# Will this change to a Trainium2 kernel pass its check?

The kernel runs 3 model parts in a row (opt350, modernb, gemma1b) on the 8 cores of one Trainium2 chip. It is written with Tile and Bass and kept as a source tree under src/, which a build step joins into one file. The check builds it, runs it in the instruction-level simulator with the race detector on, and compares the outputs with a reference. The source before the change passes.

## The change

~~~diff
--- a/src/gemma1b/layer.py
+++ b/src/gemma1b/layer.py
@@ -13,8 +13,9 @@
 from src.modernb import plan as modernb_plan
 Exp = mybir.ActivationFunctionType.Exp
 Gelu = mybir.ActivationFunctionType.Gelu_apprx_tanh
-def keys(cx, g, s, after):
-    g.staged[s] = cx.stream.load(*plan.cache(cx, "k", s, g.kst[s][:]), after=after)
+def keys(cx, g, s, lo, hi, after=()):
+    dst, src = plan.cache(cx, "k", s, g.kst[s][:])
+    g.staged[s] = g.staged.get(s, []) + cx.stream.load(dst[:, lo:hi], src[:, lo:hi], after=after)
 def values(cx, g, s, after=()):
     g.values.append(cx.stream.load(*plan.cache(cx, "v", s, g.v[:, s, 0:17, :]), after=after))
 def turn_waiting(cx, g):
@@ -23,20 +24,21 @@
     for lanes in ((cx.act, cx.act), (cx.act, cx.act), (cx.act, cx.act), (cx.act,)):
         cache.turn_keys(cx, g, *lanes)
 def key_weights(cx, g, m, t, sent):
-    m.w.update(cx.stream.run(modernb_plan.loads(cx, m, 3), after=[sent]))
+    modernb_plan.load(cx, m, 3, [sent])
     g.w.update(cx.stream.run(plan.projections(cx, g, ("wk", "wv")), after=[t.up_free], cond=cx.sp.pid == 0))
-    m.w.update(cx.stream.run(modernb_plan.down_load(cx, m, 0)))
 def first_values(cx, g):
     with section(cx, "gemma1b_values"):
         cache.clear_values(cx, g)
         values(cx, g, 0, g.keys_turned)
 def attention_weights(cx, g, m, t, sent):
-    m.w.update(cx.stream.run(modernb_plan.down_load(cx, m, 1), after=[sent]))
+    modernb_plan.load(cx, m, 4, [sent])
     g.w.update(cx.stream.run(plan.projections(cx, g, ("wq",)), after=[t.down_free], cond=cx.sp.pid == 0))
     values(cx, g, 1)
     g.w["wo"] = cx.stream.load(*plan.rows(cx, "w_o", g.wo[:]), after=[m.kv_used])
-def mlp_weights(cx, g, m):
-    g.w.update(cx.stream.run(plan.mlp_out(cx, g), after=[m.q_used, m.heads_free]))
+def mlp_weights(cx, g, half, after):
+    dst, src = plan.mlp_out(cx, g)
+    cut = slice(4 * half, 4 * half + 4)
+    g.w["wdown"] = g.w.get("wdown", []) + cx.stream.load(dst[:, cut], src[:, cut], after=after)
 def last_weights(cx, g, m, sent):
     cx.stream.limit, cx.stream.size = LIGHT
     g.w.update(cx.stream.run(plan.mlp_in(cx, g, ("wgate", "wup")), after=[sent, m.up_free]))
@@ -62,7 +64,7 @@
         value = new_value(cx, g, v, [])
         mix = att.weigh(cx, g, r, duo, shifted, [value, *g.values])
         load_table(cx, Gelu)
-        project(cx, g, g.w, [mix])
+        mlp_weights(cx, g, 1, [project(cx, g, g.w, [mix])])
 def feed(cx, g):
     with section(cx, "gemma1b_mlp"):
         down(cx, g, g.w, [hidden(cx, g, g.w)])
--- a/src/gemma1b/plan.py
+++ b/src/gemma1b/plan.py
@@ -95,5 +95,5 @@
         cx.sp.eng.dma_start(out=t.gain4[32 * q:32 * q + 32, :], in_=src).then_inc(cx.gain_sem, 16)
     t.gain_in = (cx.gain_sem, 64)
 def mlp_out(cx, t):
-    return {"wdown": (t.wdown[:], cx.ins["gemma1b_w_down"][:, :].rearrange("(a p) n -> p a n", p=108))}
+    return t.wdown[:], cx.ins["gemma1b_w_down"][:, :].rearrange("(a p) n -> p a n", p=108)
 
--- a/src/modernb/layer.py
+++ b/src/modernb/layer.py
@@ -9,12 +9,12 @@
 from src.modernb.project import add_heads, open_sum, second_norm
 Gelu = mybir.ActivationFunctionType.Gelu_apprx_tanh
 def begin(cx, m):
-    m.w.update(cx.stream.run(plan.loads(cx, m, 0)))
+    plan.load(cx, m, 0)
     m.edge = cx.mem.place("m_edge", "act", 30 * 1024, [128, 512])
     m.tables = bands.load_turns(cx, m)
     m.built = bands.build(cx, m, m.edge)
     cx.dve.tick(cx.dve.eng.memset(m.v[:, :, :, 64:65], 1.0))
-def constants(cx, m, first, loads):
+def constants(cx, m, first, then, loads):
     with section(cx, "modernb_constants", cx.sp):
         mark = first()
         cx.read_pids(cx.sp)
@@ -23,11 +23,12 @@
         cx.marks["vcols"] = turn_vectors(cx, cx.later_vec, cx.side.take(cx.pe), N_FIRST, N_ROWS)
         cx.side.credit = [cx.marks["vcols"]]
         loads(mark)
+        then()
 def slots(cx, m):
     with section(cx, "modernb_slots"):
         bands.clear_slots(cx, m)
 def weights(cx, m, batch, after):
-    m.w.update(cx.stream.run(plan.loads(cx, m, batch), after=after))
+    plan.load(cx, m, batch, after)
 def keys(cx, m, y0, ready, meanwhile):
     with section(cx, "modernb_keys"):
         r, duo = cx.ring.take(cx.pe)
--- a/src/modernb/mlp.py
+++ b/src/modernb/mlp.py
@@ -29,7 +29,7 @@
     pe, dve = cx.pe, cx.dve
     for m in range(HT):
         if m in (0, 5):
-            pe.see(w[f"wdown{m // 5}"], ready[m // 5])
+            pe.see(w["wdown"], ready[m // 5])
         for c in range(KT):
             last = pe.eng.matmul(acc[:, c * OWN:(c + 1) * OWN], lhsT=t.wdown[:, m, c * 128:(c + 1) * 128],
                                  rhs=t.hidT[:, m, :], start=False, stop=m == HT - 1 and c == KT - 1, skip_group_check=True)
--- a/src/modernb/plan.py
+++ b/src/modernb/plan.py
@@ -57,14 +57,11 @@
     t.yT = m.place("m_yT", "act", 29152, [128, KT, OWN])
     m.expose(*t.kv, t.first, t.last, t.mine, t.y1)
     return t
-def rows(cx, t, names):
-    return {n: (getattr(t, n)[:], cx.ins[f"modernb_w_{n[1:]}"][:, :].rearrange("(j p) n -> p j n", p=128)) for n in names}
-BATCHES = (("wk",), ("wv", "wq"), ("wo", "wgate"), ("wup",))
-DOWN = ((0, 5), (5, HT))
-def loads(cx, t, batch):
-    return rows(cx, t, BATCHES[batch])
-def down_load(cx, t, part):
-    lo, hi = DOWN[part]
-    src = cx.ins["modernb_w_down"][:, :].rearrange("(j p) n -> p j n", p=128)
-    return {f"wdown{part}": (t.wdown[:, lo:hi, :], src[:, lo:hi, :])}
+BATCHES = ((("wk", 0, 3),), (("wk", 3, 6), ("wv", 0, 6), ("wq", 0, 6)), (("wgate", 0, 6), ("wo", 0, 3)),
+           (("wo", 3, 6), ("wup", 0, 6)), (("wdown", 0, 9),))
+def load(cx, t, batch, after=()):
+    for name, lo, hi in BATCHES[batch]:
+        src = cx.ins[f"modernb_w_{name[1:]}"][:, :].rearrange("(j p) n -> p j n", p=128)
+        t.w[name] = t.w.get(name, []) + cx.stream.load(getattr(t, name)[:, lo:hi, :], src[:, lo:hi, :], after)
+        after = ()
 
--- a/src/opt350/layer.py
+++ b/src/opt350/layer.py
@@ -9,7 +9,7 @@
 from src.opt350.ffn import add_peers, down, down_turned, hidden, own_base
 from src.opt350.project import first_norm, open_projection, out_projection
 from src.opt350.second_norm import rest as norm_rest
-from src.opt350.second_norm import second_norm
+from src.opt350.second_norm import second_norm, spread_rows
 def begin(cx, t):
     cx.read_pids(cx.dve)
     t.loaded = cx.stream.run(plan.qkv_loads(cx, t))
@@ -30,6 +30,8 @@
 def open_project(cx, t):
     t.open = cx.ring.take(cx.pe)
     return open_projection(cx, t, t.w, t.open[1])
+def spread_gains(cx, t):
+    spread_rows(cx, t)
 def project(cx, t):
     with section(cx, "opt350_project"):
         r, acc = t.open
--- a/src/opt350/plan.py
+++ b/src/opt350/plan.py
@@ -28,6 +28,7 @@
     t.mask_t = m.place("o_mask_t", "act", 28 * K + 512, [128, 2, 128])
     t.pick = m.place("o_pick", "act", 29 * K, [128, 2, 128])
     t.gm = m.place("o_gm", "const", 3072, [OWN + 1, 2, D])
+    t.gmrow = m.place("o_gmrow", "act", 25312, [65, D])
     t.heads = m.place("o_heads", "act", 21696, [128, KT, OWN])
     t.xown = m.place("o_xown", "act", 23232, [OWN, D])
     t.xn = m.place("o_xn", "act", 0, [OWN, D])
@@ -48,13 +49,10 @@
     w = {n: (getattr(t, n)[:], ins[f"opt350_w_{n[1]}"][:, :].rearrange("(p j) n -> p j n", j=KT)) for n in ("wq", "wk", "wv")}
     return {"x0": x["x0"], "x1": x["x1"], **w, **x}
 def small_loads(cx, t):
-    ins = cx.ins
-    wide = lambda name: ins[name][:].unsqueeze(0).to_broadcast([OWN, D])
+    row = lambda name: cx.ins[f"opt350_{name}"][:].unsqueeze(0)
     return {
-        "rows0": (t.gm[OWN:OWN + 1, 0, :], ins["opt350_b_o"][:].unsqueeze(0)),
-        "rows1": (t.gm[OWN:OWN + 1, 1, :], ins["opt350_b_down"][:].unsqueeze(0)),
-        "gm0": (t.gm[0:OWN, 0, :], wide("opt350_g_m")),
-        "gm1": (t.gm[0:OWN, 1, :], wide("opt350_b_m")),
+        "rows0": (t.gm[OWN:OWN + 1, 0, :], row("b_o")), "rows1": (t.gm[OWN:OWN + 1, 1, :], row("b_down")),
+        "gm0": (t.gmrow[0:1, :], row("g_m")), "gm1": (t.gmrow[64:65, :], row("b_m")),
     }
 def load_own(cx, t):
     cx.read_pids(cx.pool)
--- a/src/opt350/second_norm.py
+++ b/src/opt350/second_norm.py
@@ -1,5 +1,21 @@
 from src.common.norm import Stats, affine_rows, row_stats
 from src.opt350.config import EPS, OWN
+def spread_rows(cx, t):
+    pe = cx.pe
+    r, spare = cx.ring.take(pe)
+    for i, duo, lane in ((0, spare, cx.act), (1, cx.side.take(pe), cx.dve)):
+        pe.see(t.w[f"gm{i}"])
+        row = slice(64 * i, 64 * i + 1)
+        for n in (0, 1):
+            cut = slice(n * 512, (n + 1) * 512)
+            last = pe.eng.matmul(duo[0:OWN, cut], lhsT=cx.ones[row, 0:OWN], rhs=t.gmrow[row, cut], start=True, stop=True)
+        lane.see(pe.tick(last))
+        copy = lane.eng.copy if lane is cx.act else lane.eng.tensor_copy
+        mark = lane.tick(copy(t.gm[0:OWN, i, :], duo[0:OWN, :]))
+        if i == 0:
+            cx.ring.give(r, mark)
+            cx.dve.see(mark)
+    cx.side.credit = [mark]
 def second_norm(cx, t, acc, marks):
     st = Stats(cx.stat, OWN, 2)
     halves = [acc[0:OWN, 0:512], acc[0:OWN, 512:1024]]
--- a/src/schedule.py
+++ b/src/schedule.py
@@ -39,13 +39,14 @@
             opt.heads(cx, t)
     tokens = [[flat(t.x1P[:, d, 4 * h:4 * h + 4, :]) for d in range(3)] for h in (0, 1)]
     with exchange.four(cx, tokens[0] + tokens[1]) as peers:
-        modernb.constants(cx, m, lambda: opt.open_project(cx, t), lambda sent: (
-            modernb.weights(cx, m, 1, [sent]), gemma.keys(cx, g, 0, [t.east_free])))
+        modernb.constants(cx, m, lambda: opt.open_project(cx, t), lambda: opt.spread_gains(cx, t), lambda sent: (
+            modernb.weights(cx, m, 1, [sent]), gemma.keys(cx, g, 0, 0, 8, [t.east_free])))
         opt.project(cx, t)
         for h in (0, 1):
             peers.send(tokens[h], [flat(t.x1T[:, 4 * h:4 * h + 4, :])] * 3, h == 1)
     with exchange.four(cx, [flat(x) for half in t.part_in for x in half]) as peers:
-        opt.up_own(cx, t, lambda sent: (gemma.keys(cx, g, 1, [sent, t.wo_free]), modernb.weights(cx, m, 2, [])))
+        opt.up_own(cx, t, lambda sent: (gemma.keys(cx, g, 0, 8, 17, [sent]), gemma.keys(cx, g, 1, 0, 17, [t.wo_free]),
+                                        modernb.weights(cx, m, 2, [])))
         opt.peers(cx, t)
         peers.send([flat(x) for x in t.part_in[0]], [flat(x) for x in t.part_out[0]], False)
         opt.peers_rest(cx, t)
@@ -65,7 +66,7 @@
     modernb.attention(cx, m, acc)
     store(cx, outs[0], t.y0, y0_in, 96, 0, 48)
     with exchange.from_zero(cx, g.got[:], [g.pack[:, r, :] for r in range(8)]):
-        modernb.feed(cx, m, acc, lambda: gemma.small(cx, g), lambda: gemma.mlp_weights(cx, g, m))
+        modernb.feed(cx, m, acc, lambda: gemma.small(cx, g), lambda: gemma.mlp_weights(cx, g, 0, [m.q_used, m.heads_free]))
         gemma.tokens(cx, g, m)
     with exchange.to_zero(cx, slots(y1_in, 48), [m.y1[:]], long=True):
         modernb.out(cx, m, acc)
~~~

## Review

The change moves loads in src/schedule.py, adds the o_gmrow tile at act offset 25312 in src/opt350/plan.py, and adds spread_rows in src/opt350/second_norm.py. Which neighbours does src/opt350/plan.py place near that offset, and which loads does small_loads feed?

~~~text
$ cat -n src/opt350/plan.py | sed -n '1,80p'
1	from types import SimpleNamespace
2	from concourse import bass
3	from src.common.arena import BF, F32, K
4	from src.opt350.config import BLK, D, HT, KT, OWN, TOK
5	def place(cx):
6	    m = cx.mem
7	    t = SimpleNamespace()
8	    t.x = m.place("o_x", "east", 0, [128, BLK, D])
9	    t.xT = m.place("o_xT", "east", 12 * K, [128, KT, TOK])
10	    t.wq = m.place("o_wq", "east", 24 * K, [128, KT, 128])
11	    t.wk = m.place("o_wk", "east", 26 * K, [128, KT, 128])
12	    t.wv = m.place("o_wv", "east", 28 * K, [128, KT, 128])
13	    t.wo = m.place("o_wo", "mid", 0, [128, KT, D])
14	    cx.up = m.place("up", "up", 0, [128, 16 * K])
15	    t.wup = cx.up[:, 0:8 * K].rearrange("p (j c) -> p j c", j=KT)
16	    t.wdown = cx.up[:, 8 * K:16 * K].rearrange("p (j c) -> p j c", j=HT)
17	    t.qT = m.place("o_qT", "act", 0, [128, TOK])
18	    t.kT = m.place("o_kT", "act", 1536, [128, TOK])
19	    t.v = m.place("o_v", "act", 3072, [128, BLK, 2, 65])
20	    t.pT = m.place("o_pT", "act", 4672, [128, 2, 2688])
21	    t.peak = m.place("o_peak", "act", 15424, [128, 16], F32)
22	    t.shift = m.place("o_shift", "act", 15488, [128, BLK, 128])
23	    t.aug = m.place("o_aug", "act", 17024, [128, TOK])
24	    t.mix = m.place("o_mix", "act", 18560, [128, BLK, 2, 64])
25	    t.rsum = m.place("o_rsum", "act", 20096, [128, BLK, 2], F32)
26	    t.mixT = m.place("o_mixT", "act", 20160, [128, TOK])
27	    t.mask_s = m.place("o_mask_s", "act", 28 * K, [128, 2, 128])
28	    t.mask_t = m.place("o_mask_t", "act", 28 * K + 512, [128, 2, 128])
29	    t.pick = m.place("o_pick", "act", 29 * K, [128, 2, 128])
30	    t.gm = m.place("o_gm", "const", 3072, [OWN + 1, 2, D])
31	    t.heads = m.place("o_heads", "act", 21696, [128, KT, OWN])
32	    t.xown = m.place("o_xown", "act", 23232, [OWN, D])
33	    t.xn = m.place("o_xn", "act", 0, [OWN, D])
34	    t.x1T = m.place("o_x1T", "act", 2 * K, [128, KT, OWN])
35	    t.x1P = m.place("o_x1P", "act", 3584, [128, 3, KT, OWN])
36	    t.hidT = m.place("o_hidT", "act", 8448, [128, HT, 4 * OWN])
37	    t.y0 = m.place("o_y0", "eastmid", 44544, [OWN, D])
38	    t.part_out = [[m.place(f"o_part_out{h}{d}", "act", 17408 + 768 * (3 * h + d), [128, 4, OWN]) for d in range(3)]
39	                  for h in (0, 1)]
40	    t.part_in = [[m.place(f"o_part_in{h}{d}", "act", 23552 + 768 * (3 * h + d), [128, 4, OWN]) for d in range(3)]
41	                 for h in (0, 1)]
42	    t.tmp = m.place("o_tmp", "act", 3584, [OWN, D], F32)
43	    m.expose(t.mixT, t.heads, t.x1T, t.x1P, t.y0, *t.part_out[0], *t.part_out[1], *t.part_in[0], *t.part_in[1])
44	    return t
45	def qkv_loads(cx, t):
46	    ins = cx.ins
47	    x = {f"x{b}": (t.x[:, b, :], ins["opt350_x"][b * 128:(b + 1) * 128, :]) for b in range(BLK)}
48	    w = {n: (getattr(t, n)[:], ins[f"opt350_w_{n[1]}"][:, :].rearrange("(p j) n -> p j n", j=KT)) for n in ("wq", "wk", "wv")}
49	    return {"x0": x["x0"], "x1": x["x1"], **w, **x}
50	def small_loads(cx, t):
51	    ins = cx.ins
52	    wide = lambda name: ins[name][:].unsqueeze(0).to_broadcast([OWN, D])
53	    return {
54	        "rows0": (t.gm[OWN:OWN + 1, 0, :], ins["opt350_b_o"][:].unsqueeze(0)),
55	        "rows1": (t.gm[OWN:OWN + 1, 1, :], ins["opt350_b_down"][:].unsqueeze(0)),
56	        "gm0": (t.gm[0:OWN, 0, :], wide("opt350_g_m")),
57	        "gm1": (t.gm[0:OWN, 1, :], wide("opt350_b_m")),
58	    }
59	def load_own(cx, t):
60	    cx.read_pids(cx.pool)
61	    src = cx.ins["opt350_x"][bass.ds(cx.pool.pid * OWN, OWN), :]
62	    cx.pool.eng.dma_start(out=t.xown[:], in_=src).then_inc(cx.own_sem, 16)
63	    return (cx.own_sem, 16)
64	def out_load(cx, t):
65	    return {"wo": (t.wo[:], cx.ins["opt350_w_o"][:, :].rearrange("(j p) n -> p j n", p=128))}
66	def up_loads(cx, t, lo, hi):
67	    w = cx.ins["opt350_w_up"][:, :].rearrange("(j p) n -> p j n", p=128)
68	    return {f"wup{c}": (t.wup[:, :, c * 512:(c + 1) * 512], w[:, :, c * 512:(c + 1) * 512]) for c in range(lo, hi)}
69	def down_loads(cx, t):
70	    w = cx.ins["opt350_w_down"][:, :].rearrange("(j p) n -> p j n", p=128)
71	    return {f"wdown{c}": (t.wdown[:, c * 4:(c + 1) * 4, :], w[:, c * 4:(c + 1) * 4, :]) for c in range(2)}
~~~

The file places o_xown at act 23232 and six o_part_in tiles from act 23552 in steps of 768, so o_gmrow at 25312 lies among the o_part_in tiles, which are exposed to peers. In what order does src/schedule.py run the steps?

~~~text
$ cat -n src/schedule.py | sed -n '1,80p'
1	from src.common import exchange
2	from src.common.arena import F32
3	from src.common.consts import build_consts32, place_consts
4	from src.common.core import Core
5	from src.common.rings import Side
6	from src.common.section import section
7	from src.gemma1b import layer as gemma
8	from src.gemma1b import plan as gemma_plan
9	from src.modernb import layer as modernb
10	from src.modernb import plan as modernb_plan
11	from src.opt350 import layer as opt
12	from src.opt350 import plan as opt_plan
13	def slots(tile, rows):
14	    return [[tile[rows * (r // 4):rows * (r // 4) + rows, r % 4, :]] for r in range(7)]
15	def store(cx, out, own, tile, rows, lo, hi):
16	    nc, n = cx.nc, hi - lo
17	    nc.sync.dma_start(out=out[lo:hi, :], in_=own[lo:hi, :])
18	    theirs = out[rows:8 * rows, :].rearrange("(r p) f -> p r f", p=rows)[lo:hi]
19	    for at, first, ranks in ((0, 0, 4), (n, 4, 3)):
20	        nc.sync.dma_start(out=theirs[:, first:first + ranks], in_=tile[at:at + n, 0:ranks, :], cond=cx.sp.pid == 0)
21	def run(tc, ins, outs):
22	    nc = tc.nc
23	    cx = Core(tc, ins, outs)
24	    cx.side = Side(cx.duos[3])
25	    cx.stat = cx.mem.place("stat", "const", 7168, [128, 64], F32)
26	    place_consts(cx)
27	    t, m, g = opt_plan.place(cx), modernb_plan.place(cx), gemma_plan.place(cx)
28	    y0_in = cx.mem.place("y0_in", "eastmid", 17408, [96, 4, 1024])
29	    y1_in = cx.mem.place("y1_in", "west", 36864, [96, 4, 768])
30	    cx.mem.expose(y0_in, y1_in)
31	    acc = cx.duos[3]
32	    flat = lambda x: x[:, :, :].rearrange("p a c -> p (a c)")
33	    with exchange.alltoall(cx, t.heads[:], t.mixT[:], "R p (S c) -> S p R c"):
34	        with section(cx, "opt350_heads"):
35	            opt.begin(cx, t)
36	            modernb.begin(cx, m)
37	            gemma_plan.load_gain(cx, g)
38	            build_consts32(cx)
39	            opt.heads(cx, t)
40	    tokens = [[flat(t.x1P[:, d, 4 * h:4 * h + 4, :]) for d in range(3)] for h in (0, 1)]
41	    with exchange.four(cx, tokens[0] + tokens[1]) as peers:
42	        modernb.constants(cx, m, lambda: opt.open_project(cx, t), lambda sent: (
43	            modernb.weights(cx, m, 1, [sent]), gemma.keys(cx, g, 0, [t.east_free])))
44	        opt.project(cx, t)
45	        for h in (0, 1):
46	            peers.send(tokens[h], [flat(t.x1T[:, 4 * h:4 * h + 4, :])] * 3, h == 1)
47	    with exchange.four(cx, [flat(x) for half in t.part_in for x in half]) as peers:
48	        opt.up_own(cx, t, lambda sent: (gemma.keys(cx, g, 1, [sent, t.wo_free]), modernb.weights(cx, m, 2, [])))
49	        opt.peers(cx, t)
50	        peers.send([flat(x) for x in t.part_in[0]], [flat(x) for x in t.part_out[0]], False)
51	        opt.peers_rest(cx, t)
52	        peers.send([flat(x) for x in t.part_in[1]], [flat(x) for x in t.part_out[1]], True)
53	        modernb.slots(cx, m)
54	    pieces = lambda x: [flat(x[:, 6 * h:6 * h + 6, :]) for h in (0, 1)]
55	    links = {-2: ([flat(m.kv[0])], [flat(m.last)]), -1: (pieces(m.kv[1]), pieces(m.mine)),
56	             1: (pieces(m.kv[2]), pieces(m.mine)), 2: ([flat(m.kv[3])], [flat(m.first)])}
57	    with exchange.neighbours(cx, links):
58	        opt.down_own(cx, t, lambda sent: gemma.key_weights(cx, g, m, t, sent), lambda: gemma.turn_waiting(cx, g),
59	                     lambda: gemma.turn_norming(cx, g))
60	        gemma.first_values(cx, g)
61	        modernb.keys(cx, m, t.y0, t.y0_marks, lambda: opt.rest(cx, t))
62	    with exchange.to_zero(cx, slots(y0_in, 48), [t.y0[0:48, :]], long=True):
63	        modernb.queries(cx, m, lambda sent: gemma.attention_weights(cx, g, m, t, sent))
64	        modernb.windows(cx, m, acc)
65	    modernb.attention(cx, m, acc)
66	    store(cx, outs[0], t.y0, y0_in, 96, 0, 48)
67	    with exchange.from_zero(cx, g.got[:], [g.pack[:, r, :] for r in range(8)]):
68	        modernb.feed(cx, m, acc, lambda: gemma.small(cx, g), lambda: gemma.mlp_weights(cx, g, m))
69	        gemma.tokens(cx, g, m)
70	    with exchange.to_zero(cx, slots(y1_in, 48), [m.y1[:]], long=True):
71	        modernb.out(cx, m, acc)
72	    x2 = g.x2[:].rearrange("p j c -> p (j c)")
73	    with exchange.gather(cx, g.x2all[:].rearrange("p r j c -> p r (j c)"), x2, "R p c -> S p R c"):
74	        gemma.attention(cx, g)
75	    store(cx, outs[1], m.y1, y1_in, 48, 0, 48)
76	    with exchange.to_zero(cx, slots(y0_in, 48), [t.y0[48:96, :]], long=True, last=True):
77	        pass
78	    quarter = [slice(288 * q, 288 * q + 288) for q in range(4)]
79	    with exchange.to_zero(cx, [[g.parts[16 * r:16 * r + 16, cut] for cut in quarter] for r in range(1, 8)],
80	                          [g.part_out[32 * q:32 * q + 16, :] for q in range(4)], last=True):
~~~

Placement showed o_gmrow overlapping o_part_in in the act region by address, with the order not yet known. What does the file that drives the opt350 steps start?

~~~text
$ cat -n src/opt350/layer.py | sed -n '1,80p'
1	from src.common.consts import FIRST_VECTORS, LATER_VECTORS, build_consts, load_vectors
2	from src.common.section import section
3	from src.common.stream import FULL
4	from src.common.ahead import warm
5	from src.opt350 import plan
6	from src.opt350.attention import attention
7	from src.opt350.config import OWN
8	from src.opt350.causal import build_masks
9	from src.opt350.ffn import add_peers, down, down_turned, hidden, own_base
10	from src.opt350.project import first_norm, open_projection, out_projection
11	from src.opt350.second_norm import rest as norm_rest
12	from src.opt350.second_norm import second_norm
13	def begin(cx, t):
14	    cx.read_pids(cx.dve)
15	    t.loaded = cx.stream.run(plan.qkv_loads(cx, t))
16	    cx.stream.limit, cx.stream.size = FULL
17	    t.w = cx.stream.run({**plan.small_loads(cx, t), **plan.out_load(cx, t), **plan.up_loads(cx, t, 0, 1)})
18	    cx.later_vec = load_vectors(cx, cx.sp, LATER_VECTORS)
19	    t.w.update(cx.stream.run({**plan.up_loads(cx, t, 1, 2), **plan.down_loads(cx, t)}))
20	    build_consts(cx)
21	    t.masks = build_masks(cx, t)
22	    t.w["xown"] = plan.load_own(cx, t)
23	    t.vec = load_vectors(cx, cx.act, FIRST_VECTORS)
24	    dve = cx.dve
25	    dve.tick(dve.eng.memset(t.shift[:], 0.0))
26	    t.ones = dve.tick(dve.eng.memset(t.v[:, :, :, 64:65], 1.0))
27	def heads(cx, t):
28	    warm(cx, 10)
29	    attention(cx, t)
30	def open_project(cx, t):
31	    t.open = cx.ring.take(cx.pe)
32	    return open_projection(cx, t, t.w, t.open[1])
33	def project(cx, t):
34	    with section(cx, "opt350_project"):
35	        r, acc = t.open
36	        marks = out_projection(cx, t, t.w, acc)
37	        t.wo_free = marks[-1]
38	        warm(cx, 6, cx.side.take(cx.pe))
39	        s, duo = cx.ring.take(cx.pe)
40	        t.x1 = first_norm(cx, t, acc, marks, duo)
41	        cx.ring.give(r, t.scaled[0], t.scaled[1])
42	        cx.ring.give(s, *t.x1)
43	def up_own(cx, t, loads):
44	    with section(cx, "opt350_up_own", cx.sp, by_lanes=[t.hidT]):
45	        cx.pe.see(*t.x1)
46	        t.hid_own = hidden(cx, t, t.w, t.x1T[:], 0, 1, [])
47	        loads(t.hid_own[0])
48	def peers(cx, t):
49	    with section(cx, "opt350_peers", by_lanes=[t.hidT]):
50	        t.hid_peers = hidden(cx, t, t.w, t.x1P[:].rearrange("p d j c -> p j d c"), 1, 3, [])
51	        t.up_free = cx.pe.last()
52	        down_turned(cx, t, t.w, 0, t.hid_peers)
53	def peers_rest(cx, t):
54	    with section(cx, "opt350_peers_rest", by_lanes=[t.hidT]):
55	        down_turned(cx, t, t.w, 1, t.hid_peers)
56	def down_own(cx, t, loads, waiting, norming):
57	    acc = cx.duos[3]
58	    with section(cx, "opt350_down_own", by_lanes=[t.hidT, t.y0]):
59	        loads(own_base(cx, t, acc, t.w))
60	        t.down_free = down(cx, t, t.w, acc, t.hid_own)
61	        waiting()
62	        marks = add_peers(cx, t, acc)
63	        norming()
64	        warm(cx, 12)
65	        second_norm(cx, t, acc, marks)
66	def rest(cx, t):
67	    norm_rest(cx, t)
~~~

The order printed is opt.begin, then constants, opt.project, and the exchange that takes the o_part_in tiles as its slots. Hazards now named are o_gmrow against o_part_in and o_xown, the ring credits, and the lost waits on key and down loads. How does constants take its callbacks?

~~~text
$ cat -n src/modernb/layer.py | sed -n '1,80p'
1	from concourse import mybir
2	from src.common.consts import N_FIRST, N_ROWS, turn_vectors
3	from src.common.section import section
4	from src.common.ahead import load_table
5	from src.modernb import bands, mlp, plan, qkv, scores, window
6	from src.modernb.enter import enter
7	from src.modernb.mix import mix
8	from src.modernb.probs import close_probs, open_probs
9	from src.modernb.project import add_heads, open_sum, second_norm
10	Gelu = mybir.ActivationFunctionType.Gelu_apprx_tanh
11	def begin(cx, m):
12	    m.w.update(cx.stream.run(plan.loads(cx, m, 0)))
13	    m.edge = cx.mem.place("m_edge", "act", 30 * 1024, [128, 512])
14	    m.tables = bands.load_turns(cx, m)
15	    m.built = bands.build(cx, m, m.edge)
16	    cx.dve.tick(cx.dve.eng.memset(m.v[:, :, :, 64:65], 1.0))
17	def constants(cx, m, first, loads):
18	    with section(cx, "modernb_constants", cx.sp):
19	        mark = first()
20	        cx.read_pids(cx.sp)
21	        r, duo = cx.ring.take(cx.pe)
22	        cx.ring.give(r, bands.finish(cx, m, m.edge, m.built, m.tables, duo))
23	        cx.marks["vcols"] = turn_vectors(cx, cx.later_vec, cx.side.take(cx.pe), N_FIRST, N_ROWS)
24	        cx.side.credit = [cx.marks["vcols"]]
25	        loads(mark)
26	def slots(cx, m):
27	    with section(cx, "modernb_slots"):
28	        bands.clear_slots(cx, m)
29	def weights(cx, m, batch, after):
30	    m.w.update(cx.stream.run(plan.loads(cx, m, batch), after=after))
31	def keys(cx, m, y0, ready, meanwhile):
32	    with section(cx, "modernb_keys"):
33	        r, duo = cx.ring.take(cx.pe)
34	        mark = enter(cx, m, y0, ready, duo)
35	        cx.ring.give(r, mark, m.xT_mark)
36	        meanwhile()
37	        m.kv_used = qkv.keys_values(cx, m, m.w, [mark], [])
38	def queries(cx, m, loads):
39	    with section(cx, "modernb_queries"):
40	        m.q_mark = qkv.queries(cx, m, m.w)
41	        loads(m.q_used)
42	def windows(cx, m, acc):
43	    with section(cx, "modernb_windows"):
44	        m.pad = cx.pool.tick(cx.pool.eng.memset(m.pT[:, 1152:1216], 0.0))
45	        m.opened = scores.open_scores(cx, m, [])
46	        open_sum(cx, m, acc, [])
47	        m.kv_free = [window.cut(cx, cx.dve, m, 0, 6), window.cut(cx, cx.act, m, 6, 6)]
48	def attention(cx, m, acc):
49	    with section(cx, "modernb_attention"):
50	        scores.close_scores(cx, m, m.opened, [m.kv_free[0], m.q_mark])
51	        scores.lower(cx, m)
52	        v = window.values(cx, m, [m.kv_free[1]])
53	        probs = open_probs(cx, m, [])
54	        aug = scores.shift(cx, m)
55	        p = close_probs(cx, m, probs, aug)
56	        load_table(cx, Gelu)
57	        mixT = mix(cx, m, [*p, *v, m.pad])
58	        m.heads_free = add_heads(cx, m, m.w, acc, [mixT])
59	        m.h2_mark = second_norm(cx, m, acc, m.heads_free)
60	def feed(cx, m, acc, first, loads):
61	    with section(cx, "modernb_mlp"):
62	        first()
63	        hid = mlp.gate_up(cx, m, m.w, [m.h2_mark])
64	        m.up_free = cx.pe.last()
65	        m.picked = mlp.down(cx, m, m.w, acc, hid)
66	        loads()
67	def out(cx, m, acc):
68	    with section(cx, "modernb_out"):
69	        mlp.turn_out(cx, m, [mlp.keep(cx, m, acc)])
~~~

The change takes a ring slot and the side duo inside constants while open_project still holds one ring slot. What do the ring's take, give and credit do?

~~~text
$ cat -n src/common/rings.py | sed -n '1,70p'
1	from src.common.arena import BF
2	class DuoRing:
3	    def __init__(self, duos):
4	        self.duos = duos
5	        self.credit = [()] * len(duos)
6	        self.turn = 0
7	    def take(self, pe):
8	        i = self.turn % len(self.duos)
9	        self.turn += 1
10	        pe.see(*self.credit[i])
11	        return i, self.duos[i]
12	    def give(self, i, *marks):
13	        self.credit[i] = marks
14	class Side:
15	    def __init__(self, duo):
16	        self.duo, self.credit = duo, []
17	    def take(self, pe):
18	        pe.see(*self.credit)
19	        return self.duo
20	def as_bf16(duo):
21	    return duo.bitcast(BF)
~~~

DuoRing.take makes the PE see the credit of its slot. Where does src/modernb/plan.py place its tiles?

~~~text
$ cat -n src/modernb/plan.py | sed -n '1,72p'
1	from types import SimpleNamespace
2	from src.common.arena import F32
3	from src.modernb.config import D, EDGE, FF, HALF, HT, KT, OWN, WIN
4	def place(cx):
5	    m = cx.mem
6	    t = SimpleNamespace(w={})
7	    t.wk = m.place("m_wk", "west", 0, [128, KT, D])
8	    t.wv = m.place("m_wv", "west", 9216, [128, KT, D])
9	    t.wq = m.place("m_wq", "west", 18432, [128, KT, D])
10	    t.wo = m.place("m_wo", "west", 27648, [128, KT, D])
11	    t.wdown = m.place("m_wdown", "west", 36864, [128, HT, D])
12	    t.wgate = m.place("m_wgate", "down", 0, [128, KT, FF])
13	    t.wup = m.place("m_wup", "down", 13824, [128, KT, FF])
14	    t.mask = m.place("m_mask", "const", 7488, [128, WIN])
15	    t.maskT = m.place("m_maskT", "const", 7840, [HALF, 2, OWN])
16	    t.sel = m.place("m_sel", "const", 8032, [12, KT, HALF])
17	    t.cosT = m.place("m_cosT", "const", 9088, [128, OWN], F32)
18	    t.sinT = m.place("m_sinT", "const", 9280, [128, OWN], F32)
19	    t.rot = m.place("m_rot", "const", 9472, [128, 128])
20	    t.sign = m.place("m_sign", "const", 9728, [128, 1], F32)
21	    t.kv = [m.place(f"m_kv{i}", "act", 17408 + 1280 * i, [128, 2 * KT, (EDGE, OWN, OWN, EDGE)[i]]) for i in range(4)]
22	    t.first = m.place("m_first", "act", 15360, [128, 2 * KT, EDGE])
23	    t.last = m.place("m_last", "act", 15872, [128, 2 * KT, EDGE])
24	    t.h = m.place("m_h", "act", 0, [96, D])
25	    t.hT = m.place("m_hT", "act", 1536, [128, KT, OWN])
26	    t.kb = m.place("m_kb", "act", 2112, [128, KT, OWN])
27	    t.k1 = m.place("m_k1", "act", 2688, [128, KT, OWN], F32)
28	    t.k2 = m.place("m_k2", "act", 3840, [128, KT, OWN], F32)
29	    t.qb = m.place("m_qb", "act", 4992, [128, KT, OWN])
30	    t.q1 = m.place("m_q1", "act", 5568, [128, KT, OWN], F32)
31	    t.q2 = m.place("m_q2", "act", 6720, [128, KT, OWN], F32)
32	    t.mine = m.place("m_mine", "act", 7936, [128, 2 * KT, OWN])
33	    t.qT = m.place("m_qT", "act", 9088, [128, KT, OWN])
34	    t.win = m.place("m_win", "act", 9728, [128, 2 * KT, WIN])
35	    t.turns = m.place("m_turns", "act", 35 * 1024, [OWN, 2, 4, 32])
36	    t.v = m.place("m_v", "act", 31 * 1024, [HALF, 2, 12, 65])
37	    t.pT = m.place("m_pT", "act", 22528, [HALF, 12 * 96 + 64])
38	    t.mix = m.place("m_mix", "act", 24960, [128, KT, 64])
39	    t.mixT = m.place("m_mixT", "act", 25728, [128, KT, OWN])
40	    t.neg = m.place("m_neg", "act", 14080, [128, KT], F32)
41	    t.shift = m.place("m_shift", "act", 14112, [128, KT, 2])
42	    t.aug = m.place("m_aug", "act", 14144, [12, 128])
43	    t.rsum = m.place("m_rsum", "act", 14080, [128, KT], F32)
44	    t.xT = m.place("m_xT", "act", 26752, [128, KT, OWN])
45	    t.c = m.place("m_c", "act", 25216, [128, KT, OWN], F32)
46	    t.cg = m.place("m_cg", "act", 3840, [128, KT, OWN], F32)
47	    t.vb = m.place("m_vb", "act", 2112, [128, KT, OWN])
48	    t.sqb = m.place("m_sqb", "act", 2688, [128, KT, OWN])
49	    t.ms = m.place("m_ms", "act", 27328, [OWN, 1], F32)
50	    t.rstd = m.place("m_rstd", "act", 27360, [OWN, 1], F32)
51	    t.diag = m.place("m_diag", "act", 27392, [OWN, OWN], F32)
52	    t.h2T = m.place("m_h2T", "act", 28576, [128, KT, OWN])
53	    t.gelu = m.place("m_gelu", "act", 27712, [128, HT, OWN])
54	    t.hidT = m.place("m_hidT", "act", 0, [128, HT, OWN])
55	    t.y1 = m.place("m_y1", "act", 1024, [OWN, D])
56	    t.y1T = m.place("m_y1T", "act", 2560, [128, KT, 16])
57	    t.yT = m.place("m_yT", "act", 29152, [128, KT, OWN])
58	    m.expose(*t.kv, t.first, t.last, t.mine, t.y1)
59	    return t
60	def rows(cx, t, names):
61	    return {n: (getattr(t, n)[:], cx.ins[f"modernb_w_{n[1:]}"][:, :].rearrange("(j p) n -> p j n", p=128)) for n in names}
62	BATCHES = (("wk",), ("wv", "wq"), ("wo", "wgate"), ("wup",))
63	DOWN = ((0, 5), (5, HT))
64	def loads(cx, t, batch):
65	    return rows(cx, t, BATCHES[batch])
66	def down_load(cx, t, part):
67	    lo, hi = DOWN[part]
68	    src = cx.ins["modernb_w_down"][:, :].rearrange("(j p) n -> p j n", p=128)
69	    return {f"wdown{part}": (t.wdown[:, lo:hi, :], src[:, lo:hi, :])}
~~~

Where do the gemma tiles lie?

~~~text
$ cat -n src/gemma1b/plan.py | sed -n '1,80p'
1	from types import SimpleNamespace
2	from src.common.arena import F32
3	from src.gemma1b.config import BLK, D, E, HID, HID4, KT, OUT4, OWN, TOK
4	SMALL = 4608
5	def place(cx):
6	    m = cx.mem
7	    t = SimpleNamespace(w={}, turned_keys=0, keys_turned=[], staged={}, values=[])
8	    t.kT = m.place("g_kT", "east", 0, [128, OWN, 2, BLK, 128])
9	    t.kst = [m.place(f"g_kst{s}", "eastmid", 17408 + 8704 * s, [128, BLK, E]) for s in range(OWN)]
10	    t.v = m.place("g_v", "eastmid", 26112, [128, OWN, BLK + 1, E])
11	    t.wgate = m.place("g_wgate", "down", 0, [128, KT, HID])
12	    t.wup = m.place("g_wup", "down", 15552, [128, KT, HID])
13	    view = lambda lo, n: cx.up[:, lo:lo + KT * n].rearrange("p (j c) -> p j c", j=KT)
14	    t.wk, t.wv, t.wq = view(0, E), view(KT * E, E), view(2 * KT * E, 1024)
15	    t.wo = m.place("g_wo", "west", 0, [128, 8, D])
16	    t.wdown = m.place("g_wdown", "west", 18432, [108, 8, D])
17	    t.gain4 = m.place("g_gain4", "const", 2432, [128, OUT4])
18	    at = SMALL
19	    def small(name, shape, dtype=F32):
20	        nonlocal at
21	        size = (4 if dtype is F32 else 2)
22	        for n in shape[1:]:
23	            size *= n
24	        out = m.place(f"g_{name}", "act", at, shape, dtype)
25	        at += -(-size // 32) * 32
26	        return out
27	    bf = cx.ones.dtype
28	    t.pack = small("pack", [128, 8, 36], bf)
29	    t.got = small("got", [128, 36], bf)
30	    t.xq = small("xq", [128, KT, TOK], bf)
31	    t.xsq = small("xsq", [128, KT, TOK])
32	    t.xsum = small("xsum", [128, TOK])
33	    t.xsum6 = small("xsum6", [128, 6, TOK])
34	    t.part6 = small("part6", [128, 6, TOK])
35	    t.parts6 = small("parts6", [96, 3])
36	    t.ms6 = small("ms6", [96, 1])
37	    t.rstd6 = small("rstd6", [96, 1])
38	    t.diag6 = small("diag6", [96, 96])
39	    t.sq6 = small("sq6", [128, 6, 2, TOK])
40	    t.gain = small("gain", [128, 4, KT])
41	    t.gqk = small("gqk", [128, 5, 2])
42	    t.tail = small("tail", [1, 128], bf)
43	    t.x = small("x", [128, KT, OWN])
44	    t.xg1 = small("xg1", [128, KT, OWN])
45	    t.sq = small("sq", [128, KT, OWN])
46	    t.part2 = small("part2", [128, OWN], bf)
47	    t.ms2 = small("ms2", [128, OWN])
48	    t.rstd2 = small("rstd2", [128, OWN])
49	    t.vraw = small("vraw", [128, 2, TOK])
50	    t.qk = small("qk", [128, 5, 2, TOK])
51	    t.turn = small("turn", [128, 5, 2, TOK])
52	    t.turned = small("turned", [128, 5, 2, TOK])
53	    t.peak = small("peak", [128, 8])
54	    t.top = small("top", [8, 1])
55	    t.tops = small("tops", [8, OWN, BLK + 1, 4])
56	    t.pT = small("pT", [128, OWN, BLK + 1, 4], bf)
57	    t.sums = small("sums", [128, 8])
58	    t.rsum = small("rsum", [128, 8])
59	    t.mixT = small("mixT", [128, 8, OWN], bf)
60	    t.y = small("y", [128, KT, OWN])
61	    t.x2 = small("x2", [128, KT, OWN])
62	    t.x2all = small("x2all", [128, 8, KT, OWN])
63	    t.sq2 = small("sq2", [128, 8, KT, OWN])
64	    t.xg = small("xg", [128, KT, 32], bf)
65	    t.part4 = small("part4", [128, 32])
66	    t.high = small("high", [128, KT, 32], bf)
67	    t.low = small("low", [128, KT, 32], bf)
68	    t.ms4 = small("ms4", [128, 1])
69	    t.rstd4 = small("rstd4", [128, 1])
70	    t.sumsq = small("sumsq", [128, 1])
71	    t.gelu = small("gelu", [128, HID4], bf)
72	    t.hid = small("hid", [128, HID4], bf)
73	    t.hidT = small("hidT", [108, 2, 128], bf)
74	    t.part_out = small("part_out", [128, OUT4], bf)
75	    t.parts = small("parts", [128, D], bf)
76	    t.sum8 = small("sum8", [128, 32], bf)
77	    t.sum4 = small("sum4", [128, 32])
78	    t.squares = small("squares", [128, OUT4], bf)
79	    t.yg = small("yg", [128, OUT4])
80	    t.y2 = small("y2", [128, OUT4], bf)
~~~

src/schedule.py imports Core and builds cx from it. How many duos does the ring hold, and which engine is the stream lane?

~~~text
$ cat -n src/common/core.py | sed -n '1,80p'
1	from src.common.arena import Arena
2	from src.common.lanes import Lane
3	from src.common.rings import DuoRing
4	from src.common.stream import Stream
5	class Core:
6	    def __init__(self, tc, ins, outs):
7	        nc = tc.nc
8	        self.tc, self.nc, self.ins, self.outs = tc, nc, ins, outs
9	        self.pe = Lane(tc, nc.tensor, "pe")
10	        self.act = Lane(tc, nc.scalar, "act")
11	        self.dve = Lane(tc, nc.vector, "dve")
12	        self.pool = Lane(tc, nc.gpsimd, "pool")
13	        self.sp = Lane(tc, nc.sync, "sp")
14	        self.lanes = (self.pe, self.act, self.dve, self.pool, self.sp)
15	        self.fin = tc.alloc_semaphore("fin")
16	        self.mem = Arena(nc)
17	        self.duos = self.mem.duos
18	        self.stream = Stream(tc, self.sp)
19	        self.ring = DuoRing(self.duos[:3])
20	        self.marks, self.long, self.tables = {}, None, 0
21	        self.vec_sem = [tc.alloc_semaphore("vec_sp"), tc.alloc_semaphore("vec_act")]
22	        self.own_sem = tc.alloc_semaphore("own")
23	        self.gain_sem = tc.alloc_semaphore("gain")
24	        self.turn_sem = tc.alloc_semaphore("turn")
25	    def in_order(self):
26	        self.tc.no_sync_barrier()
27	    def read_pids(self, *lanes):
28	        for lane in lanes:
29	            lane.pid = lane.eng.partition_id()
~~~

The plans call place and expose of an arena that has not been read. How does src/common/arena.py place tiles and what does it check or reserve?

~~~text
$ cat -n src/common/arena.py | sed -n '1,70p'
1	from concourse import mybir
2	BF = mybir.dt.bfloat16
3	F32 = mybir.dt.float32
4	SIZE = {BF: 2, F32: 4}
5	K = 1024
6	BASE = 16896
7	SPANS = {
8	    "const": (BASE, 10 * K),
9	    "east": (BASE + 10 * K, 30 * K),
10	    "mid": (BASE + 40 * K, 16 * K),
11	    "eastmid": (BASE + 10 * K, 46 * K),
12	    "up": (BASE + 56 * K, 32 * K),
13	    "down": (BASE + 88 * K, 32 * K),
14	    "west": (BASE + 120 * K, 51 * K),
15	    "act": (BASE + 171 * K, 36 * K),
16	}
17	class Arena:
18	    def __init__(self, nc):
19	        self.nc = nc
20	        self.placed, self.bytes, self.exposed = {}, {}, []
21	        self.duos = [nc.alloc_psum_tensor(f"duo{i}", [128, 1024], F32) for i in range(4)]
22	    def place(self, name, span, at, shape, dtype=BF):
23	        first, room = SPANS[span]
24	        size = SIZE[dtype]
25	        for n in shape[1:]:
26	            size *= n
27	        assert at % 32 == 0 and at + size <= room, (name, at, size, room)
28	        t = self.nc.alloc_sbuf_tensor_at(name, list(shape), dtype, offset=first + at)
29	        self.placed[name] = t
30	        self.bytes[t.name] = (first + at, first + at + size)
31	        return t
32	    def expose(self, *tensors):
33	        self.exposed += [self.bytes[t.name] for t in tensors]
34	    def private(self, t):
35	        if t.name not in self.bytes:
36	            return True
37	        lo, hi = self.bytes[t.name]
38	        return all(hi <= a or b <= lo for a, b in self.exposed)
39	    def tensors(self):
40	        return [*self.placed.values(), *self.duos]
~~~

Arena offsets are fixed by hand; cx.ring is duos[:3] with three slots, and open_project, constants, spread_rows and project would take four in turn. With three slots, the fourth take would return the duo that t.open still holds as acc. How does first_norm in src/opt350/project.py use acc and duo?

~~~text
$ cat -n src/opt350/project.py | sed -n '1,60p'
1	from src.common.consts import column
2	from src.common.norm import Stats, row_stats, scale_rows
3	from src.common.turn import affine_out, turn_rows
4	from src.opt350.config import EPS, KT, OWN
5	def add_row(cx, t, acc, i, ready):
6	    pe = cx.pe
7	    pe.see(*ready)
8	    for n in (0, 1):
9	        cut = slice(n * 512, (n + 1) * 512)
10	        pe.eng.matmul(acc[0:OWN, cut], lhsT=cx.ones[OWN:OWN + 1, 0:OWN], rhs=t.gm[OWN:OWN + 1, i, cut], start=True, stop=False)
11	def open_projection(cx, t, w, acc):
12	    pe = cx.pe
13	    add_row(cx, t, acc, 0, [w["rows0"], cx.marks["ones"]])
14	    pe.see(w["xown"])
15	    for n in (0, 1):
16	        cut = slice(n * 512, (n + 1) * 512)
17	        last = pe.eng.matmul(acc[0:OWN, cut], lhsT=cx.ident[0:OWN, 0:OWN], rhs=t.xown[:, cut], start=False, stop=False)
18	    return pe.tick(last)
19	def out_projection(cx, t, w, acc):
20	    pe = cx.pe
21	    pe.see(w["wo"])
22	    marks = []
23	    for n in (0, 1):
24	        cut = slice(n * 512, (n + 1) * 512)
25	        for s in range(KT):
26	            last = pe.eng.matmul(acc[0:OWN, cut], lhsT=t.heads[:, s, :], rhs=t.wo[:, s, cut], start=False, stop=s == KT - 1)
27	        marks.append(pe.tick(last))
28	    return marks
29	def first_norm(cx, t, acc, marks, duo):
30	    st = Stats(cx.stat, OWN, 2)
31	    halves = [acc[0:OWN, 0:512], acc[0:OWN, 512:1024]]
32	    rstd, off = row_stats(cx, st, list(zip(halves, marks)), EPS)
33	    a = scale_rows(cx.act, cx, t.xn[:, 0:512], halves[0], st, [off])
34	    b = scale_rows(cx.dve, cx, t.xn[:, 512:1024], halves[1], st, [rstd])
35	    out, t.scaled = [], (a, b)
36	    for lane, first, n, at in ((cx.dve, 0, 5, 0), (cx.act, 5, 3, 512)):
37	        bank = duo[:, at:at + n * OWN]
38	        full = turn_rows(cx, bank, lambda j: t.xn[:, (first + j) * 128:(first + j + 1) * 128], n, OWN,
39	                         cx.ident[0:OWN, 0:OWN], [a, b])
40	        lane.see(full)
41	        for j in range(n):
42	            gain, bias = column(cx, "opt350_g_a", first + j), column(cx, "opt350_b_a", first + j)
43	            out.append(affine_out(lane, cx, t.x1T[:, first + j, :], bank[:, j * OWN:(j + 1) * OWN], gain, bias))
44	    return out
~~~

Sections wrap groups of steps; some are given by_lanes, and constants passes cx.sp. What does a section order at entry and exit?

~~~text
$ cat -n src/common/section.py | sed -n '1,80p'
1	from contextlib import contextmanager
2	def names_in(instructions):
3	    aps = [getattr(a, "bass_ap", None) for i in instructions for a in (*i.ins, *i.outs)]
4	    return {ap.tensor.name for ap in aps if ap is not None}
5	class Open:
6	    def __init__(self, cx, closer):
7	        self.cx, self.closer, self.done, self.count = cx, closer, {}, 0
8	    def close(self, tensors):
9	        self.closer.eng.wait_ge(*self.closer.last()).then_inc(self.cx.fin, 1)
10	        self.count += 1
11	        return self.set(self.count, tensors)
12	    def set(self, count, tensors):
13	        self.done[(self.cx.fin, count)] = [t[:] for t in tensors]
14	        return count
15	    def free(self, marks, *tensors):
16	        self.closer.see(*marks)
17	        self.close(tensors)
18	@contextmanager
19	def section(cx, name, closer=None, by_lanes=()):
20	    nc, closer = cx.nc, closer or cx.pool
21	    cx.in_order()
22	    before = {i.name for i in nc.all_instructions()}
23	    state = Open(cx, closer)
24	    with cx.tc.tile_critical(name=name, done=state.done):
25	        entered = state.close([])
26	        yield state
27	        for lane in cx.lanes:
28	            if lane is not closer and lane.n:
29	                closer.see(lane.last())
30	        seen = names_in(i for i in nc.all_instructions() if i.name not in before)
31	        early = {ap.tensor.name for aps in state.done.values() for ap in aps}
32	        late = [t for t in cx.mem.tensors() if t.name in seen - early]
33	        private = {t.name for t in late if cx.mem.private(t)} | {t.name for t in by_lanes}
34	        state.set(entered, [t for t in late if t.name in private])
35	        state.close([t for t in late if t.name not in private])
36	    cx.in_order()
~~~

first_norm scales acc into o_xn and hands its marks a and b to turn_rows, whose PE wait is unread and on which the reuse of the open duo depends. Which marks does the PE see before it writes the bank in src/common/turn.py?

~~~text
$ cat -n src/common/turn.py | sed -n '1,40p'
1	from concourse import mybir
2	ALU = mybir.AluOpType
3	Identity = mybir.ActivationFunctionType.Identity
4	def affine_out(lane, cx, out, src, gain, bias=None):
5	    if lane is cx.act:
6	        kw = {} if bias is None else {"bias": bias}
7	        return lane.tick(lane.eng.activation(out, src, Identity, scale=gain, **kw))
8	    if bias is None:
9	        return lane.tick(lane.eng.tensor_scalar_mul(out, src, gain))
10	    return lane.tick(lane.eng.tensor_scalar(out, src, gain, bias, op0=ALU.mult, op1=ALU.add))
11	def turn_rows(cx, bank, rows, tiles, n, right, ready):
12	    pe = cx.pe
13	    pe.see(*ready)
14	    for j in range(tiles):
15	        last = pe.eng.matmul(bank[:, j * n:(j + 1) * n], lhsT=rows(j), rhs=right, start=j == 0, stop=j == tiles - 1)
16	    return pe.tick(last)
~~~

turn_rows makes the PE see a and b. Two-bank copies in spread_rows and the partition 64 operand stay unread. Does the changed kernel pass the check?

## Verdict

1. The change splits weight loads, and loads g_m and b_m as single rows into o_gmrow, which spread_rows broadcasts.
2. o_gmrow occupies act 25312 to 27360, after o_xown ends (23232 + 2048 = 25280) and inside the range of the six o_part_in tiles. Those are exposed, so section() releases o_gmrow when modernb_constants closes, after SP has seen the other lanes. Peer writes come in the next exchange.
3. Ring: three slots. open_project, constants and spread_rows take three, so project's take hands first_norm the duo still held as acc. turn_rows makes the PE see a and b before writing, and those marks follow the reads of acc. The second give leaves x1 as credit.
4. Keys: SP has seen east_free before the rest of kst0, and wo_free before kst1.
5. g_wdown: half 0 (west 18432 to 27648) covers m_wq, half 1 (to 36864) m_wo; SP sees q_used and heads_free first.
6. m_wdown: down sees the whole list.
7. Open: copies over two PSUM banks and operands at partition 64; likely allowed. Step 3 weighs most and comes out safe.

Forecast: passes.

## The check

~~~text
tile_stack_opt350_modernb_gemma1b.py: 49 modules, 2205 lines
Relative error of output 0 in the simulator: 3.932e-03
Relative error of output 1 in the simulator: 6.186e-03
Relative error of output 2 in the simulator: 8.832e-03
1 passed
~~~

## What the pass rests on

The kernel passed, so reuse of the open duo in first_norm held. Does the detector judge PSUM accesses by ordering between engines, and under which names does it report them?

~~~text
$ cat -n lib/concourse/race_detector.pyi | sed -n '1,80p'
(library or docs, not printed)
~~~

The slot wrap needs bands.finish and warm to take no ring slot. Does warm in src/common/ahead.py use the duo it is given when project passes the side duo?

~~~text
$ cat -n src/common/ahead.py | sed -n '1,20p'
1	def warm(cx, n, duo=None):
2	    pe = cx.pe
3	    pe.see(cx.marks["ones"])
4	    duo = duo or cx.ring.take(pe)[1]
5	    rhs = cx.ones[:].unsqueeze(1).to_broadcast([128, 4, 128])
6	    for _ in range(n):
7	        pe.eng.matmul(duo[:, 0:512], lhsT=cx.ones[:], rhs=rhs, start=True, stop=True)
8	def load_table(cx, function):
9	    act, cell = cx.act, cx.spare[0:1, cx.tables:cx.tables + 1]
10	    cx.tables += 1
11	    act.see(cx.marks["ones"])
12	    act.tick(act.eng.activation(cell, cx.ones[0:1, 0:1], function))
~~~

In lib/concourse/race_detector.pyi, one of the two cases of PsumBankConflict is a pair of engines whose accesses share both a PSUM bank and a quadrant of 32 partitions while no order holds between them; warm uses the duo it is given. first_norm now transposes into acc itself. Does the PE's wait for b protect bank 1 there, apart from its role for o_xn?

open_project, constants and spread_rows take the three ring slots, so first_norm's duo is the duo of acc. The PE waits for both a (ACT reads bank 0) and b (DVE reads bank 1) before it writes there. The patch turns the first four tiles, which need o_xn columns of a alone, into bank 1 after a alone; the other four keep both waits and use bank 0. With a separate duo that order would be sound. Here the PE can write bank 1 while DVE's scale_rows reads it, so the race detector should report an unordered PSUM access between PE and DVE.

~~~diff
--- a/src/opt350/project.py
+++ b/src/opt350/project.py
@@ -33,10 +33,10 @@
     a = scale_rows(cx.act, cx, t.xn[:, 0:512], halves[0], st, [off])
     b = scale_rows(cx.dve, cx, t.xn[:, 512:1024], halves[1], st, [rstd])
     out, t.scaled = [], (a, b)
-    for lane, first, n, at in ((cx.dve, 0, 5, 0), (cx.act, 5, 3, 512)):
+    for lane, first, n, at in ((cx.dve, 0, 4, 512), (cx.act, 4, 4, 0)):
         bank = duo[:, at:at + n * OWN]
         full = turn_rows(cx, bank, lambda j: t.xn[:, (first + j) * 128:(first + j + 1) * 128], n, OWN,
-                         cx.ident[0:OWN, 0:OWN], [a, b])
+                         cx.ident[0:OWN, 0:OWN], [a, b] if first else [a])
         lane.see(full)
         for j in range(n):
             gain, bias = column(cx, "opt350_g_a", first + j), column(cx, "opt350_b_a", first + j)
~~~

A data race: the race detector likely stops the run with PsumBankConflict or RaceCondition on the open duo, between a PE matmul of turn_rows and the DVE tensor_scalar of scale_rows in first_norm.

~~~text
tile_stack_opt350_modernb_gemma1b.py: 49 modules, 2205 lines
E   concourse.bass_interp.WorkerRaceCondition: Worker process crashed during simulation: 1 (exit code 1), 2 (exit code 1), 3 (exit code 1), 4 (exit code 1), 5 (exit code 1), 6 (exit code 1), 7 (exit code 1), 8 (exit code 1)
E   Worker 1 raised bass_rust.PsumBankConflict: PSUM bank conflict (core 0): PE WRITE(duo2) and the earlier DVE READ(duo2) both use PSUM bank 5, partitions 0-31, and nothing orders them: the earlier instruction is DVE instruction #47 and engine PE is only synchronized with DVE instructions through #46. Two engines may not access one 2048-byte PSUM bank within the same 32-partition quadrant at the same time, reads included and whether or not their bytes overlap (here partitions 0-95 on DVE and 0-127 on PE): the bank is one single-ported RAM per partition and the hardware does not arbitrate. On trn2 the NEFF runs to completion and NRT reports TRAINIUM_NC_ERROR_TYPE_PSUM_COLLISION (NRT_EXEC_COMPLETED_WITH_ERR, code 1004), a colliding read can return corrupted data and a colliding Activation or DVE write is mostly dropped; measured for every pairing of a PE write, an Activation read or write and a DVE read or write in one block, clean across quadrants and across banks. Order the two with a semaphore wait, or put them on different banks. (neuron-cc's scheduler fences such pairs, in a pass
E   Prior Instruction I-1049 : DVE TensorScalarPtr wait:S[pool]>=35 out=[dt.bfloat16@timed_kernel/o_xn_128_set+512:[[1024, 96], [1, 512]]] in=[dt.float32@duo2_set+512:[[1024, 96], [1, 512]], dt.float32@timed_kernel/stat_94_set+12:[[64, 96], [1, 1]], dt.float32@timed_kernel/stat_94_set+14:[[64, 96], [1, 1]]] op0=AluOpType.subtract reverse0=False op1=AluOpType.mult reverse1=False apply_transpose=False is_tensor_scalar_addr=False is_scalar_tensor_tensor=False is_tensor_tensor_scan=False negate_second_output=False  update:S[dve]++1 layer=timed_kernel
E   Current Instruction I-1051 :  PE Matmult wait:S[act]>=27 out=[dt.float32@duo2_set+512:[[1024, 128], [1, 96]]] in=[dt.bfloat16@timed_kernel/ident_95_set:[[128, 96], [1, 96]], dt.bfloat16@timed_kernel/o_xn_128_set:[[1024, 96], [1, 128]]] start_tensor_calc=True stop_tensor_calc=False tile_size=(128, 128) tile_position=(0, 0)  layer=timed_kernel
E   Prior READ AP: PhysicalAccessPattern(ap=[[1024, 96], [1, 512]], offset=512, dtype=dt.float32, dynamic_ap_info=None, memref='duo2', memsetref='duo2_set', shape_register=None, bass_ap=None)
E   Current WRITE AP: PhysicalAccessPattern(ap=[[1024, 128], [1, 96]], offset=512, dtype=dt.float32, dynamic_ap_info=None, memref='duo2', memsetref='duo2_set', shape_register=None, bass_ap=None)
E   Prior Instruction Traceback:
E     File "test_sim_stack_opt350_modernb_gemma1b.py", line 1161, in test_tile_stack_opt350_modernb_gemma1b
E       _rtest()
E     File "test_sim_stack_opt350_modernb_gemma1b.py", line 867, in test_tile_stack_opt350_modernb_gemma1b
E       _ret = tile_stack_opt350_modernb_gemma1b_kernel(tc, ins, outs)
E     File "src/main.py:8, in tile_stack_opt350_modernb_gemma1b_kernel
E       schedule__run(tc, ins, outs)
E     File "src/schedule.py:44, in schedule__run
E       opt350_layer__project(cx, t)
E     File "src/opt350/layer.py:42, in opt350_layer__project
E       t.x1 = opt350_project__first_norm(cx, t, acc, marks, duo)
E     File "src/opt350/project.py:34, in opt350_project__first_norm
E       b = common_norm__scale_rows(cx.dve, cx, t.xn[:, 512:1024], halves[1], st, [rstd])
E     File "src/common/norm.py:26, in common_norm__scale_rows
E       return lane.tick(lane.eng.tensor_scalar(out, src, st.mean, st.rstd, op0=common_norm__ALU.subtract, op1=common_norm__ALU.mult))
E   Current Instruction Traceback:
E     File "test_sim_stack_opt350_modernb_gemma1b.py", line 1161, in test_tile_stack_opt350_modernb_gemma1b
E       _rtest()
E     File "test_sim_stack_opt350_modernb_gemma1b.py", line 867, in test_tile_stack_opt350_modernb_gemma1b
E       _ret = tile_stack_opt350_modernb_gemma1b_kernel(tc, ins, outs)
E     File "src/main.py:8, in tile_stack_opt350_modernb_gemma1b_kernel
E       schedule__run(tc, ins, outs)
E     File "src/schedule.py:44, in schedule__run
E       opt350_layer__project(cx, t)
E     File "src/opt350/layer.py:42, in opt350_layer__project
E       t.x1 = opt350_project__first_norm(cx, t, acc, marks, duo)
E     File "src/opt350/project.py:38, in opt350_project__first_norm
E       full = common_turn__turn_rows(cx, bank, lambda j: t.xn[:, (first + j) * 128:(first + j + 1) * 128], n, opt350_config__OWN,
E     File "src/common/turn.py:15, in common_turn__turn_rows
E       last = pe.eng.matmul(bank[:, j * n:(j + 1) * n], lhsT=rows(j), rhs=right, start=j == 0, stop=j == tiles - 1)
E   (The other workers' errors are in this exception's `raised`, and on stderr.)
1 failed
~~~

## Why

open_project, constants and spread_rows take the three cx.ring slots, so project's next take gives first_norm (src/opt350/project.py) as duo the PSUM tile that it holds as acc. turn_rows makes the PE see a, the mark of ACT's read of bank 0, and b, that of DVE's read of bank 1, before it writes there; this version passed. The try wrote the first four transposes into bank 1 after a alone, and regrouped the tiles; the run raised PsumBankConflict on duo2 between DVE's read in scale_rows and the PE write. The runs do not isolate o_gmrow's placement, the g_wdown halves or the key loads. In these runs first_norm held where the PE waited for both scale_rows marks before its first transpose, and failed where it waited for ACT's alone while DVE's read of the bank it wrote was unordered.

Read before the verdict: src/opt350/plan.py:1-80, src/schedule.py:1-80, src/opt350/layer.py:1-80, src/modernb/layer.py:1-80, src/common/rings.py:1-70, src/modernb/plan.py:1-72, src/gemma1b/plan.py:1-80, src/common/core.py:1-80, src/common/arena.py:1-70, src/opt350/project.py:1-60, src/common/section.py:1-80, src/common/turn.py:1-40.
